# Will this change to a Trainium2 kernel pass its check?

The kernel runs 3 model parts in a row (wan, longf, mobilellm) on the 8 cores of one Trainium2 chip. It is written with Tile and Bass and kept as a source tree under src/, which a build step joins into one file. The check builds it, runs it in the instruction-level simulator with the race detector on, and compares the outputs with a reference. The source before the change passes.

## The change

~~~diff
--- a/src/wan/mod.py
+++ b/src/wan/mod.py
@@ -43,6 +43,8 @@
     nc, sb, vecs = kit.nc, kit.sb, kit.bank16(6)[:, 0:93]
     s.dve.after(s.pe, s.pe.did(nc.tensor.transpose(vecs, sb["vec_rows"][:, :], sb["ident"][0:93, 0:93])))
     s.dve.did(nc.vector.tensor_copy(sb["vecs"][:], vecs))
+    s.dve.after(s.dve)
+    s.dve.did(nc.vector.tensor_scalar(out=sb["vecs"][:, 12:24], in0=sb["vecs"][:, 12:24], scalar1=1.0, scalar2=None, op0=ALU.add))
     s.finish(s.dve, sb["vecs"], kit.ps[3])
     s.finish(s.pe, sb["vec_rows"], sb["ident"])
 def first(kit, s):
@@ -60,11 +62,10 @@
     return gather(kit, [rows(kit, "mod_a")], "R p f -> S (R p) f")
 def apply_first(kit, s, psum):
     nc, sb = kit.nc, kit.sb
-    add_up(kit, s, sb["mod_a_rows"][:, 0, :], psum)
-    s.dve.after(s.pe)
-    s.dve.did(nc.vector.tensor_tensor(out=sb["mod"][:, 0:24], in0=psum, in1=sb["vecs"][:, 0:24], op=ALU.add))
-    s.dve.after(s.dve)
-    return s.dve.did(nc.vector.tensor_scalar(out=sb["mod"][:, 12:24], in0=sb["mod"][:, 12:24], scalar1=1.0, scalar2=None, op0=ALU.add))
+    nc.tensor.matmul(psum, lhsT=sb["mod_a_rows"][:, 0, :], rhs=sb["halves"][:], start=True, stop=False)
+    s.act.after(s.pe, s.pe.did(nc.tensor.matmul(psum, lhsT=sb["ident_f"][:], rhs=sb["vecs"][:, 0:24], start=False, stop=True)))
+    s.finish(s.pe, sb["vecs"])
+    return s.act.did(nc.scalar.activation(sb["mod"][:, 0:24], psum, ACT.Copy))
 def second(kit, s, cols, half):
     partial(kit, s, ["w_mod_b0", "w_mod_b1", "w_mod_b2"], 1, range(12 * half, 12 * half + 12), cols, half == 1)
 def second_out(kit, s, cols, psum):
--- a/src/wan/norm.py
+++ b/src/wan/norm.py
@@ -14,92 +14,88 @@
         s.load("load_d", kit.sb[name], half(kit.sb[name], kit.ins[f"wan_{name}"], pid % 2, 0, 4), engine)
 def tile(kit, i):
     return kit.sb[f"x_half{i // 2}"][:, i % 2, :]
+class Measure:
+    def __init__(self, kit, s):
+        self.kit, self.s, self.roots = kit, s, {}
+        self.st = [kit.sb["ln_stat"][:, 21 * i:21 * i + 21] for i in range(C.TILES)]
+    def look(self, i):
+        for c in range(3):
+            stats(self.s, tile(self.kit, i), self.st[i], c, 3)
+        self.seen = moments(self.s, self.st[i], 3)
+        return self.seen
+    def root(self, i, seen):
+        self.s.act.after(self.s.dve, seen)
+        self.roots[i] = rsqrt(self.s, self.st[i][:, 20:21], self.st[i][:, 19:20], "eps6")
+    def divide(self, i):
+        self.s.dve.after(self.s.act, self.roots[i])
+        normalize(self.s, tile(self.kit, i), tile(self.kit, i), self.st[i][:, 18:19], self.st[i][:, 20:21])
+    def divide_by_act(self, i):
+        nc, (act, dve), mean, rstd = self.kit.nc, (self.s.act, self.s.dve), self.st[i][:, 18:19], self.st[i][:, 20:21]
+        dve.after(act, self.roots[i])
+        act.after(dve, dve.did(nc.vector.tensor_scalar(out=mean, in0=mean, scalar1=rstd, scalar2=-1.0, op0=ALU.mult, op1=ALU.mult)))
+        act.did(nc.scalar.activation(tile(self.kit, i), tile(self.kit, i), ACT.Identity, scale=rstd, bias=mean))
 def measure(kit):
     nc, sb = kit.nc, kit.sb
     with mod.spread_first(kit):
         with section(kit, "wan modulation a, norm") as s:
-            act, dve = s.act, s.dve
-            st = [sb["ln_stat"][:, 21 * i:21 * i + 21] for i in range(C.TILES)]
-            ends = {}
-            def look(i, other=None):
-                for c in range(3):
-                    stats(s, tile(kit, i), st[i], c, 3)
-                    if c == 0 and other is not None:
-                        mean, rstd = st[other][:, 18:19], st[other][:, 20:21]
-                        dve.after(act, ends[other])
-                        act.after(dve, dve.did(nc.vector.tensor_scalar(out=mean, in0=mean, scalar1=rstd, scalar2=-1.0, op0=ALU.mult, op1=ALU.mult)))
-                        act.did(nc.scalar.activation(tile(kit, other), tile(kit, other), ACT.Identity, scale=rstd, bias=mean))
-                moments(s, st[i], 3)
-                act.after(dve)
-                rsqrt(s, st[i][:, 20:21], st[i][:, 19:20], "eps6")
-                ends[i] = act.n
-            def divide(i):
-                dve.after(act, ends[i])
-                normalize(s, tile(kit, i), tile(kit, i), st[i][:, 18:19], st[i][:, 20:21])
+            x = Measure(kit, s)
             mod.condition(kit, s)
             nc.scalar.preload_act_table_set(EXP_SET)
             warm(kit, s, 2, 8)
-            look(0)
-            look(1, 0)
+            x.root(0, x.look(0))
+            seen = x.look(1)
+            x.divide_by_act(0)
+            x.root(1, seen)
             mod.vectors(kit, s)
             mod.first(kit, s)
-            s.sp.after(dve)
+            s.sp.after(s.dve)
             s.prefetch(2)
             load_rope(kit, s, nc.sync, kit.pid_sp)
             s.load("load_b", sb["mem"], [(sb["mem"][:], kit.ins["wan_mem"][:, :])])
             consts.load_pick(kit, s, nc.sync, kit.pid_sp)
-            look(2, 1)
-            s.finish(act, sb["x_half0"])
-            look(3)
-            divide(2)
-            divide(3)
-            s.finish(dve, sb["x_half1"])
-            s.finish(act, sb["ln_stat"], sb["eps6"])
+            x.divide_by_act(1)
+            s.finish(s.dve, sb["ln_stat"])
+            s.finish(s.act, sb["x_half0"], sb["ln_stat"], sb["eps6"])
             s.finish(s.pe, sb["heat"], kit.ps[1])
 class Turned:
     def __init__(self, kit, s):
-        self.kit, self.s, self.turned, self.emptied = kit, s, {}, {}
+        self.kit, self.s, self.turned, self.emptied, self.free = kit, s, {}, {}, {}
     def begin(self):
         kit, s = self.kit, self.s
-        warm(kit, s, 4, 14)
+        warm(kit, s, 4, 8)
         ready = mod.apply_first(kit, s, kit.bank(7)[:, 0:24])
-        s.act.after(s.dve, ready)
-        s.dve.after(s.dve, ready)
-        s.refill(s.dve, ready, "w_cq1")
+        self.free[7] = (s.act, ready)
+        s.refill(s.act, ready, "w_cq1")
+        return ready
+    def bank(self, b, k):
+        return 4 + k % 4 if b else k % 8
     def psum(self, b, k):
-        return self.kit.bank16(4 * b + k % 4)[:, 0:256]
+        return self.kit.bank16(self.bank(b, k))[:, 0:256]
     def turn(self, b, k):
         kit, pe = self.kit, self.s.pe
-        if k >= 4:
-            pe.after(*self.emptied[b, k - 4])
+        if self.bank(b, k) in self.free:
+            pe.after(*self.free[self.bank(b, k)])
         for a in range(2):
             last = kit.nc.tensor.transpose(self.psum(b, k)[:, a * 128:(a + 1) * 128], tile(kit, 2 * b + a)[:, k * 128:(k + 1) * 128], kit.sb["ident"][:])
         self.turned[b, k] = pe.did(last)
-    def modulate(self, b, k):
-        nc, sb, line, p = self.kit.nc, self.kit.sb, self.s.act if (k % 5 in (0, 2) if b else k < 8) else self.s.dve, self.psum(b, k)
+    def modulate(self, b, k, line):
+        nc, sb, p = self.kit.nc, self.kit.sb, self.psum(b, k)
         scale, shift, out = sb["mod"][:, 12 + k:13 + k], sb["mod"][:, k:k + 1], sb[f"h_t{b}"][:, k, :]
         line.after(self.s.pe, self.turned[b, k])
         if line is self.s.dve:
             n = line.did(nc.vector.tensor_scalar(out=out, in0=p, scalar1=scale, scalar2=shift, op0=ALU.mult, op1=ALU.add))
         else:
             n = line.did(nc.scalar.activation(out, p, ACT.Identity, scale=scale, bias=shift))
-        self.emptied[b, k] = (line, n)
-        self.s.touch(line, 4 * b + k % 4)
-    def run(self, b, ahead, step):
-        for k in range(C.KT + ahead):
-            if k < C.KT:
-                self.turn(b, k)
-                step()
-            if k >= ahead:
-                self.modulate(b, k - ahead)
+        self.emptied[b, k] = self.free[self.bank(b, k)] = (line, n)
+        self.s.touch(line, self.bank(b, k))
     def wait(self, b):
         for line in (self.s.act, self.s.dve):
             self.s.pe.after(line, max(n for (tiles, _), (by, n) in self.emptied.items() if tiles == b and by is line))
     def finish(self):
         s, sb = self.s, self.kit.sb
-        s.finish(s.pe, sb["x_half0"], sb["x_half1"], sb["ident"], sb["halves"], sb["mod_a_rows"], sb["heat"])
-        s.finish(s.dve, sb["mod"], sb["vecs"], sb["h_t0"], sb["h_t1"])
-        s.finish(s.act, sb["h_t0"], sb["h_t1"])
+        s.finish(s.pe, sb["x_half0"], sb["x_half1"], sb["ident"], sb["ident_f"], sb["halves"], sb["mod_a_rows"], sb["heat"])
+        s.finish(s.dve, sb["mod"], sb["h_t0"], sb["h_t1"], sb["x_half1"], sb["ln_stat"])
+        s.finish(s.act, sb["mod"], sb["h_t0"], sb["h_t1"], sb["ln_stat"], sb["eps6"])
 def rope_tables(kit, s):
     nc, sb = kit.nc, kit.sb
     for a in range(2):
--- a/src/wan/plan.py
+++ b/src/wan/plan.py
@@ -14,7 +14,7 @@
     ("brow", [128, D], BF, "w_attn", "w_cq"), ("brow_g", [128, 768], BF, "w_mod", "w_qkv"),
     ("g_q", [128, G], BF, "w_mod", "w_qkv"), ("g_k", [128, G], BF, "w_mod", "w_qkv"), ("g_ck", [128, G], BF, "w_mod", "w_qkv"),
     ("g_cq", [128, D], BF, "w_attn", "w_cq"),
-    *((f"x_half{j}", [128, 2, D], BF, "w_mod", "w_q") for j in range(2)), ("ln_stat", [128, 84], F32, "w_mod", "w_ln"), *((f"h_t{b}", [128, KT, 256], BF, "w_q", "w_qkv") for b in range(2)),
+    *((f"x_half{j}", [128, 2, D], BF, "w_mod", "w_q") for j in range(2)), ("ln_stat", [128, 84], F32, "w_mod", "w_q"), *((f"h_t{b}", [128, KT, 256], BF, "w_q", "w_qkv") for b in range(2)),
     ("cos", [128, TILES, 64], BF, "w_mod", "w_q"), ("sin", [128, TILES, 64], BF, "w_mod", "w_q"),
     ("cos2", [128, TILES, 64, 2], BF, "w_q", "w_qkv"), ("sin2", [128, TILES, 64, 2], BF, "w_q", "w_qkv"),
     ("raw", [128, 2, G], BF, "w_q", "w_qkv"), ("rope_a", [128, 2, G], BF, "w_q", "w_qkv"), ("rope_b", [128, 2, G], BF, "w_q", "w_qkv"),
--- a/src/wan/qkv.py
+++ b/src/wan/qkv.py
@@ -5,6 +5,7 @@
 from src.wan import config as C, memkv, mod, norm
 from src.wan.bias import bias_row
 QUERIES, KEYS = 0, 1
+BY_ACT = 7
 def project(kit, s, name, i, psum, step=lambda k: None):
     w = [s.weights(f"w_{name}{j}") for j in range(2)] if i == 0 else [kit.stream.get(f"w_{name}{j}") for j in range(2)]
     if name != "v":
@@ -53,13 +54,29 @@
     s.finish(s.dve, sb["raw"], sb["rope_a"], sb["rope_b"], sb["rot"], sb[gain], sb["cos2"], sb["sin2"])
 def queries(kit):
     with section(kit, "wan queries") as s:
-        tiles, at, left = norm.Turned(kit, s), [kit.bank(i)[:, 0:C.G] for i in range(C.TILES)], iter(range(C.KT))
+        tiles, x, at, left = norm.Turned(kit, s), norm.Measure(kit, s), [kit.bank(i)[:, 0:C.G] for i in range(C.TILES)], iter(range(C.KT))
+        act, dve = s.act, s.dve
         def turn(k):
             if k % 2 == 0 and (j := next(left, None)) is not None:
                 tiles.turn(1, j)
-                tiles.modulate(1, j)
-        tiles.begin()
-        tiles.run(0, 3, lambda: None)
+                tiles.modulate(1, j, act if j % 5 in (0, 2) else dve)
+        seen = [x.look(i) for i in (2, 3)]
+        ready = tiles.begin()
+        act.after(act, ready)
+        for k in range(8):
+            tiles.turn(0, k)
+        for k in range(BY_ACT):
+            tiles.modulate(0, k, act)
+            if k in (2, 4):
+                x.root(1 + k // 2, seen[k // 2 - 1])
+        for k in range(8, C.KT):
+            tiles.turn(0, k)
+        dve.after(act, ready)
+        for k in range(BY_ACT, C.KT):
+            tiles.modulate(0, k, dve)
+        for i in (2, 3):
+            x.divide(i)
+        s.pe.after(dve)
         for _ in range(2):
             turn(0)
         tiles.wait(0)
~~~

## Review

The diff moves the LayerNorm of tiles 2 and 3 from the section named "wan modulation a, norm" into wan queries, and lets ln_stat live until w_q. What does the unchanged src/wan/norm.py say about the old order of measure, Turned and the imports that the new class Measure uses?

~~~text
$ cat -n src/wan/norm.py | sed -n '1,80p'
1	from src.common import consts
2	from src.common.base import ACT, ALU, EXP_SET
3	from src.common.lines import section
4	from src.common.norms import moments, normalize, rsqrt, stats
5	from src.common.warm import warm
6	from src.wan import config as C, mod
7	from src.wan.tokens import half
8	def load(kit, s, piece, *queues):
9	    x = kit.sb[f"x_half{piece}"]
10	    for i, (engine, pid) in enumerate(queues):
11	        s.load(f"load_x{piece}", x, half(x, kit.ins["wan_x"], pid % 2, 2 * piece, 2)[i::len(queues)], engine)
12	def load_rope(kit, s, engine, pid):
13	    for name in ("cos", "sin"):
14	        s.load("load_d", kit.sb[name], half(kit.sb[name], kit.ins[f"wan_{name}"], pid % 2, 0, 4), engine)
15	def tile(kit, i):
16	    return kit.sb[f"x_half{i // 2}"][:, i % 2, :]
17	def measure(kit):
18	    nc, sb = kit.nc, kit.sb
19	    with mod.spread_first(kit):
20	        with section(kit, "wan modulation a, norm") as s:
21	            act, dve = s.act, s.dve
22	            st = [sb["ln_stat"][:, 21 * i:21 * i + 21] for i in range(C.TILES)]
23	            ends = {}
24	            def look(i, other=None):
25	                for c in range(3):
26	                    stats(s, tile(kit, i), st[i], c, 3)
27	                    if c == 0 and other is not None:
28	                        mean, rstd = st[other][:, 18:19], st[other][:, 20:21]
29	                        dve.after(act, ends[other])
30	                        act.after(dve, dve.did(nc.vector.tensor_scalar(out=mean, in0=mean, scalar1=rstd, scalar2=-1.0, op0=ALU.mult, op1=ALU.mult)))
31	                        act.did(nc.scalar.activation(tile(kit, other), tile(kit, other), ACT.Identity, scale=rstd, bias=mean))
32	                moments(s, st[i], 3)
33	                act.after(dve)
34	                rsqrt(s, st[i][:, 20:21], st[i][:, 19:20], "eps6")
35	                ends[i] = act.n
36	            def divide(i):
37	                dve.after(act, ends[i])
38	                normalize(s, tile(kit, i), tile(kit, i), st[i][:, 18:19], st[i][:, 20:21])
39	            mod.condition(kit, s)
40	            nc.scalar.preload_act_table_set(EXP_SET)
41	            warm(kit, s, 2, 8)
42	            look(0)
43	            look(1, 0)
44	            mod.vectors(kit, s)
45	            mod.first(kit, s)
46	            s.sp.after(dve)
47	            s.prefetch(2)
48	            load_rope(kit, s, nc.sync, kit.pid_sp)
49	            s.load("load_b", sb["mem"], [(sb["mem"][:], kit.ins["wan_mem"][:, :])])
50	            consts.load_pick(kit, s, nc.sync, kit.pid_sp)
51	            look(2, 1)
52	            s.finish(act, sb["x_half0"])
53	            look(3)
54	            divide(2)
55	            divide(3)
56	            s.finish(dve, sb["x_half1"])
57	            s.finish(act, sb["ln_stat"], sb["eps6"])
58	            s.finish(s.pe, sb["heat"], kit.ps[1])
59	class Turned:
60	    def __init__(self, kit, s):
61	        self.kit, self.s, self.turned, self.emptied = kit, s, {}, {}
62	    def begin(self):
63	        kit, s = self.kit, self.s
64	        warm(kit, s, 4, 14)
65	        ready = mod.apply_first(kit, s, kit.bank(7)[:, 0:24])
66	        s.act.after(s.dve, ready)
67	        s.dve.after(s.dve, ready)
68	        s.refill(s.dve, ready, "w_cq1")
69	    def psum(self, b, k):
70	        return self.kit.bank16(4 * b + k % 4)[:, 0:256]
71	    def turn(self, b, k):
72	        kit, pe = self.kit, self.s.pe
73	        if k >= 4:
74	            pe.after(*self.emptied[b, k - 4])
75	        for a in range(2):
76	            last = kit.nc.tensor.transpose(self.psum(b, k)[:, a * 128:(a + 1) * 128], tile(kit, 2 * b + a)[:, k * 128:(k + 1) * 128], kit.sb["ident"][:])
77	        self.turned[b, k] = pe.did(last)
78	    def modulate(self, b, k):
79	        nc, sb, line, p = self.kit.nc, self.kit.sb, self.s.act if (k % 5 in (0, 2) if b else k < 8) else self.s.dve, self.psum(b, k)
80	        scale, shift, out = sb["mod"][:, 12 + k:13 + k], sb["mod"][:, k:k + 1], sb[f"h_t{b}"][:, k, :]
~~~

The old measure looked at and divided all four tiles in one section and ended x_half1 on dve. Line 4 imports moments, normalize, rsqrt and stats from src/common/norms.py. Which of them wait on a load, which return a count that Measure.look and Measure.root can use, and where do they wait on the same engine?

~~~text
$ cat -n src/common/norms.py | sed -n '1,60p'
1	from src.common.base import ACT, ALU
2	def rsqrt(s, out, x, eps, scale=1.0):
3	    act = s.act
4	    act.did(act.engine.activation(out, x, ACT.Ln, bias=s.kit.sb[eps][0:x.shape[0], :], scale=scale))
5	    act.after(act)
6	    return act.did(act.engine.activation(out, out, ACT.Exp, scale=-0.5))
7	def rsqrt_once(s, out, x, eps, scale=1.0):
8	    return s.act.did(s.act.engine.activation(out, x, ACT.Abs_reciprocal_sqrt, bias=s.kit.sb[eps][0:x.shape[0], :], scale=scale))
9	def stats(s, x, st, c, chunks):
10	    n = x.shape[1] // chunks
11	    return s.dve.did(s.dve.engine.bn_stats(out=st[:, 6 * c:6 * c + 6], in_=x[:, c * n:(c + 1) * n]))
12	def moments(s, st, chunks):
13	    s.dve.after(s.dve)
14	    end = 6 * chunks
15	    return s.dve.did(s.dve.engine.bn_aggr(out=st[:, end:end + 2], in_=st[:, 0:end].rearrange("p (c s) -> p c s", s=6)))
16	def normalize(s, out, x, mean, rstd):
17	    return s.dve.did(s.dve.engine.tensor_scalar(out=out, in0=x, scalar1=mean, scalar2=rstd, op0=ALU.subtract, op1=ALU.mult))
~~~

Lines 11 to 17 of norms.py show that stats, moments and normalize return a dve count, and lines 2 to 6 that rsqrt returns the act count of its Exp. None of those lines holds an explicit wait for a load. Line 3 of norm.py takes section from src/common/lines.py. What do after, did, finish, refill and touch there order?

~~~text
$ cat -n src/common/lines.py | sed -n '1,80p'
1	from contextlib import contextmanager
2	class Line:
3	    def __init__(self, engine, sem):
4	        self.engine, self.sem, self.n = engine, sem, 0
5	    def did(self, inst, by=1):
6	        inst.then_inc(self.sem, by)
7	        self.n += by
8	        return self.n
9	    def after(self, line, n=None):
10	        self.engine.wait_ge(line.sem, line.n if n is None else n)
11	class Section:
12	    def __init__(self, kit):
13	        nc, sem = kit.nc, kit.sems
14	        self.kit, self.done, self.loaded, self.read, self.groups, self.touched, self.recent = kit, {}, {}, {}, {}, {}, []
15	        self.pe, self.dve, self.act = Line(nc.tensor, sem["pe"]), Line(nc.vector, sem["dve"]), Line(nc.scalar, sem["act"])
16	        self.pool, self.sp = Line(nc.gpsimd, sem["pool"]), Line(nc.sync, sem["sp"])
17	    def finish(self, line, *tensors, n=None):
18	        self.done.setdefault((line.sem, line.n if n is None else n), []).extend(t[:] for t in tensors)
19	    def claim(self, line, *tensors):
20	        line.engine.clobber_nop([line.engine.lower_ap(t[:]) for t in tensors])
21	    def touch(self, line, *banks):
22	        for bank in banks:
23	            self.touched[line.sem, bank // 2] = line.n
24	    def load(self, group, tensor, parts, engine=None, reads=()):
25	        engine = engine or self.kit.nc.sync
26	        sem = self.kit.sems[group]
27	        entry = self.groups.setdefault(group, [sem, 0, []])
28	        for dst, src in parts:
29	            engine.dma_start(out=dst, in_=src).then_inc(sem, 16)
30	            entry[1] += 16
31	        entry[2] += [tensor, *reads]
32	    def weights(self, name, line=None):
33	        stream = self.kit.stream
34	        slot = stream.slot(name)
35	        if slot in self.loaded:
36	            (line or self.pe).engine.wait_ge(stream.sems[slot], self.loaded[slot])
37	        return stream.get(name)
38	    def drop(self, name, line=None, n=None, hold=False):
39	        stream, line = self.kit.stream, line or self.pe
40	        self.read[stream.slot(name)] = (line, line.n if n is None else n)
41	        stream.release(name)
42	        if not hold:
43	            self.refill()
44	    def release(self, name):
45	        self.kit.stream.release(name)
46	    def refill(self, line=None, n=None, upto=None, pace=None):
47	        stream = self.kit.stream
48	        if line:
49	            self.sp.after(line, n)
50	        while (slot := stream.free(upto)) is not None:
51	            if slot in self.read:
52	                self.sp.after(*self.read[slot])
53	            if pace and len(self.recent) >= pace:
54	                self.sp.engine.wait_ge(*self.recent[-pace])
55	            self.loaded[slot] = stream.issue(self.loaded.get(slot, 0))
56	            self.recent.append((stream.sems[slot], self.loaded[slot]))
57	    def prefetch(self, count, engine=None):
58	        stream = self.kit.stream
59	        for _ in range(count):
60	            slot = stream.free(None)
61	            self.loaded[slot] = stream.issue(engine=engine)
62	    def keep(self, *names, line=None):
63	        stream, line = self.kit.stream, line or self.pe
64	        for name in names:
65	            self.read[stream.slot(name)] = (line, line.n)
66	    def close(self):
67	        stream = self.kit.stream
68	        for slot, (line, n) in self.read.items():
69	            if slot not in self.loaded:
70	                self.finish(line, stream.slots[slot], n=n)
71	        for (sem, pair), n in self.touched.items():
72	            self.done.setdefault((sem, n), []).append(self.kit.ps[pair][:])
73	        for line in (self.pe, self.dve, self.act, self.pool, self.sp):
74	            if line.n:
75	                self.done.setdefault((line.sem, line.n), [])
76	        for sem, n, tensors in self.groups.values():
77	            self.done.setdefault((sem, n), []).extend(t[:] for t in tensors)
78	        for slot, n in self.loaded.items():
79	            self.done.setdefault((stream.sems[slot], n), []).append(stream.slots[slot][:])
80	@contextmanager
~~~

The same source lines of norms.py leave the modulation side open: the diff puts the plus-one in mod.vectors and sums in PSUM with ident_f. What does src/wan/mod.py say of the waits and the finish calls around vectors, first and apply_first?

~~~text
$ cat -n src/wan/mod.py | sed -n '1,80p'
1	from src.common.base import ACT, ALU, BF
2	from src.common.exchange import gather
3	from src.common.lines import section
4	from src.wan import config as C
5	def load_cond(kit, s, engine):
6	    s.load("load_l", kit.sb["cond_row"], [(kit.sb["cond_row"][:], kit.ins["wan_cond"][:, :])], engine)
7	def load_vectors(kit, s, engine):
8	    sb, ins = kit.sb, kit.ins
9	    rows, blocks = sb["vec_rows"], lambda x: x.rearrange("(a b) -> a b", b=128)
10	    s.load("load_a", rows, [
11	        (rows[0:72, :], blocks(ins["wan_b_mod"][:])), (rows[72:89, :], blocks(ins["wan_b_up"][0:2176])),
12	        (rows[89:90, :], blocks(ins["wan_b_up"][2112:2240])), (rows[90:93, :], blocks(ins["wan_b_v"][:])),
13	    ], engine)
14	def partial(kit, s, names, per, blocks, psum, last_of_all=True):
15	    views = [s.weights(n) for n in names]
16	    for b in blocks:
17	        for k in range(3):
18	            w = views[k // per][:, k % per, b * 128:b * 128 + 128]
19	            last = kit.nc.tensor.matmul(psum[:, b:b + 1], lhsT=w, rhs=kit.sb["cond"][:, k:k + 1], start=k == 0, stop=k == 2)
20	    s.pe.did(last)
21	    for n in names if last_of_all else ():
22	        s.drop(n, hold=True)
23	def rows_out(kit, s, cols, psum, rows, psum_out):
24	    nc, parts = kit.nc, rows.shape[1]
25	    s.dve.after(s.pe)
26	    s.dve.did(nc.vector.tensor_copy(cols, psum))
27	    s.pe.after(s.dve)
28	    for i in range(parts):
29	        last = nc.tensor.transpose(psum_out[:, 128 * i:128 * i + 128], cols[:, 12 * i:12 * i + 12], kit.sb["ident_f"][:])
30	    s.dve.after(s.pe, s.pe.did(last))
31	    s.dve.did(nc.vector.tensor_copy(rows, psum_out.rearrange("p (a f) -> p a f", a=parts)))
32	def add_up(kit, s, rows, psum):
33	    return s.pe.did(kit.nc.tensor.matmul(psum, lhsT=rows, rhs=kit.sb["halves"][:], start=True, stop=True))
34	def condition(kit, s):
35	    nc, sb, (pe, act), cond = kit.nc, kit.sb, (s.pe, s.act), kit.bank(7)[:, 0:3]
36	    for k in range(3):
37	        last = nc.tensor.matmul(cond[:, k:k + 1], lhsT=sb["cond_row"][0:1, k * 128:k * 128 + 128], rhs=sb["ones_sq"][0:1, 0:1], start=True, stop=True)
38	    act.after(pe, pe.did(last))
39	    act.did(nc.scalar.activation(sb["cond"][:], cond, ACT.Silu))
40	    s.finish(act, kit.ps[3])
41	    s.finish(pe, sb["cond_row"], sb["ones_sq"])
42	def vectors(kit, s):
43	    nc, sb, vecs = kit.nc, kit.sb, kit.bank16(6)[:, 0:93]
44	    s.dve.after(s.pe, s.pe.did(nc.tensor.transpose(vecs, sb["vec_rows"][:, :], sb["ident"][0:93, 0:93])))
45	    s.dve.did(nc.vector.tensor_copy(sb["vecs"][:], vecs))
46	    s.finish(s.dve, sb["vecs"], kit.ps[3])
47	    s.finish(s.pe, sb["vec_rows"], sb["ident"])
48	def first(kit, s):
49	    sb = kit.sb
50	    cols, rows = kit.bank(5)[:, 0:12], kit.bank(4)[0:12, 0:128]
51	    s.pe.after(s.act, 1)
52	    partial(kit, s, ["w_mod_a0", "w_mod_a1"], 2, range(12), cols)
53	    rows_out(kit, s, sb["mod_a"][:], cols, sb["mod_a_row"][:], rows)
54	    s.finish(s.dve, sb["mod_a"], sb["mod_a_row"], kit.ps[2])
55	    s.finish(s.pe, sb["cond"], sb["ident_f"])
56	def rows(kit, name):
57	    flat = lambda x: x[:].rearrange("p a f -> p (a f)")
58	    return flat(kit.sb[f"{name}_rows"]), flat(kit.sb[f"{name}_row"])
59	def spread_first(kit):
60	    return gather(kit, [rows(kit, "mod_a")], "R p f -> S (R p) f")
61	def apply_first(kit, s, psum):
62	    nc, sb = kit.nc, kit.sb
63	    add_up(kit, s, sb["mod_a_rows"][:, 0, :], psum)
64	    s.dve.after(s.pe)
65	    s.dve.did(nc.vector.tensor_tensor(out=sb["mod"][:, 0:24], in0=psum, in1=sb["vecs"][:, 0:24], op=ALU.add))
66	    s.dve.after(s.dve)
67	    return s.dve.did(nc.vector.tensor_scalar(out=sb["mod"][:, 12:24], in0=sb["mod"][:, 12:24], scalar1=1.0, scalar2=None, op0=ALU.add))
68	def second(kit, s, cols, half):
69	    partial(kit, s, ["w_mod_b0", "w_mod_b1", "w_mod_b2"], 1, range(12 * half, 12 * half + 12), cols, half == 1)
70	def second_out(kit, s, cols, psum):
71	    sb = kit.sb
72	    rows_out(kit, s, sb["mod_b"][:], cols, sb["mod_b_row"][:], psum)
73	    s.finish(s.dve, sb["mod_b"], sb["mod_b_row"], kit.ps[2], kit.ps[3])
74	    s.finish(s.pe, sb["cond"], sb["ident_f"])
75	def sums(kit, s):
76	    nc, sb, psum = kit.nc, kit.sb, kit.bank(6)[:, 0:48]
77	    for i in range(2):
78	        add_up(kit, s, sb["mod_b_rows"][:, i, :], psum[:, 24 * i:24 * i + 24])
79	    s.dve.after(s.pe)
80	    order = lambda x, names: x.rearrange(f"p ({names} b) -> p t i b", t=2, i=2)
~~~

lines.py 9 to 23 show that after waits for a count of one line and that finish and touch note a count per semaphore; mod.py 42 to 67 give the old plus-one and the old dve write of mod. One point is open: does the section, from line 80 of lines.py, order x_half1, vecs, ln_stat and eps6 across its edges?

~~~text
$ cat -n src/common/lines.py | sed -n '78,130p'
78	        for slot, n in self.loaded.items():
79	            self.done.setdefault((stream.sems[slot], n), []).append(stream.slots[slot][:])
80	@contextmanager
81	def section(kit, name):
82	    s = Section(kit)
83	    with kit.tc.tile_critical(name=name, done=s.done):
84	        yield s
85	        s.close()
~~~

Lines 80 to 85 show that a section is one tile_critical with a done map and no explicit wait inside, so edges between sections rest on Tile and on that map; what Tile does with an access missing from the map is open. The diff changes ln_stat in src/wan/plan.py. With which dtypes, and until which stage, are vecs, ln_stat and x_half1 placed?

~~~text
$ cat -n src/wan/plan.py | sed -n '1,60p'
1	from src.common.base import BF, F32
2	from src.wan.config import D, G, H, HALF, HEADS, HT, KT, TILES
3	STAGES = ["w_mod", "w_ln", "w_q", "w_qkv", "w_attn", "w_mix", "w_o", "w_cq", "w_cross", "w_co", "w_up", "w_down", "w_out"]
4	BUFFERS = [
5	    ("cond_row", [1, 384], BF, "w_mod", "w_ln"), ("cond", [128, 3], BF, "w_mod", "w_attn"),
6	    ("vec_rows", [93, 128], BF, "w_mod", "w_ln"), ("vecs", [128, 93], F32, "w_mod", "w_up"),
7	    ("mod_a", [128, 12], F32, "w_mod", "w_ln"), ("mod_a_row", [12, 1, 128], F32, "w_mod", "w_q"), ("mod_a_rows", [96, 1, 128], F32, "w_mod", "w_q"),
8	    ("mod_b", [128, 24], F32, "w_qkv", "w_qkv"), ("mod_b_row", [12, 2, 128], F32, "w_qkv", "w_attn"), ("mod_b_rows", [96, 2, 128], F32, "w_qkv", "w_attn"),
9	    ("gate_rows", [12, 2, 128], BF, "w_qkv", "w_attn"),
10	    ("mod", [128, 72], F32, "w_mod", "w_co"),
11	    ("mem", [128, D], BF, "w_mod", "w_qkv"), ("mem_t", [128, KT, 128], BF, "w_qkv", "w_qkv"),
12	    ("mk", [128, G], BF, "w_qkv", "w_qkv"), ("memkv", [128, 6, 128], BF, "w_qkv", "w_o"),
13	    ("memkv_all", [128, 8, 6, 128], BF, "w_qkv", "w_cross"),
14	    ("brow", [128, D], BF, "w_attn", "w_cq"), ("brow_g", [128, 768], BF, "w_mod", "w_qkv"),
15	    ("g_q", [128, G], BF, "w_mod", "w_qkv"), ("g_k", [128, G], BF, "w_mod", "w_qkv"), ("g_ck", [128, G], BF, "w_mod", "w_qkv"),
16	    ("g_cq", [128, D], BF, "w_attn", "w_cq"),
17	    *((f"x_half{j}", [128, 2, D], BF, "w_mod", "w_q") for j in range(2)), ("ln_stat", [128, 84], F32, "w_mod", "w_ln"), *((f"h_t{b}", [128, KT, 256], BF, "w_q", "w_qkv") for b in range(2)),
18	    ("cos", [128, TILES, 64], BF, "w_mod", "w_q"), ("sin", [128, TILES, 64], BF, "w_mod", "w_q"),
19	    ("cos2", [128, TILES, 64, 2], BF, "w_q", "w_qkv"), ("sin2", [128, TILES, 64, 2], BF, "w_q", "w_qkv"),
20	    ("raw", [128, 2, G], BF, "w_q", "w_qkv"), ("rope_a", [128, 2, G], BF, "w_q", "w_qkv"), ("rope_b", [128, 2, G], BF, "w_q", "w_qkv"),
21	    ("rot", [128, 2, TILES, G], BF, "w_q", "w_qkv"), ("square", [128, 512], BF, "w_q", "w_cq"),
22	    ("ssq", [128, 9], F32, "w_q", "w_qkv"), ("sum_row", [9, 128], F32, "w_qkv", "w_qkv"), ("sum_rows", [72, 128], F32, "w_qkv", "w_qkv"),
23	    ("rstd", [128, 9], F32, "w_qkv", "w_qkv"), ("stat", [128, 64], F32, "w_o", "w_co"),
24	    ("diag8", [128, 8, 128], BF, "w_qkv", "w_qkv"), ("diag4", [128, 4, 128], BF, "w_o", "w_cross"), ("diag_m", [128, 128], BF, "w_qkv", "w_qkv"),
25	    *((f"k_{o}{h}", [128, 512], BF, "w_qkv", "w_attn") for h in range(HEADS) for o in ("own", "oth")),
26	    ("v_own", [128, TILES, G], BF, "w_qkv", "w_attn"), ("v_oth", [128, TILES, G], BF, "w_qkv", "w_attn"),
27	    *((f"q_t{h}", [128, 512], BF, "w_qkv", "w_attn") for h in range(HEADS)),
28	    ("prob_wide", [128, 3, 1024], BF, "w_attn", "w_attn"), ("prob_t_wide", [128, 3, 1024], BF, "w_attn", "w_attn"),
29	    ("diag", [128, 3, 2, 128], BF, "w_attn", "m_attn"), ("att_stat", [128, 24], F32, "w_attn", "m_attn"),
30	    *((f"mix{h}", [128, 8, 64], BF, "w_attn", "w_mix") for h in range(3)), *((f"mix_all{h}", [128, 8, 64], BF, "w_attn", "w_o") for h in range(3)),
31	    ("x_own", [128, D], BF, "w_attn", "w_o"), ("gate2", [128, D], BF, "w_attn", "w_o"), ("gate5", [128, D], BF, "w_attn", "l_o"),
32	    ("x1", [128, D], F32, "w_o", "w_up"), ("b_co", [128, D], BF, "w_attn", "w_o"), ("b_down", [128, D], BF, "w_up", "w_up"), ("x1_b", [128, D], BF, "w_o", "w_o"), *((f"x1_t{c}", [128, 4, 128], BF, "w_o", "w_cq") for c in range(3)),
33	    ("q2", [128, D], BF, "w_o", "w_cq"), *((f"q2_t{c}", [128, 4, 128], BF, "w_o", "w_cross") for c in range(3)), ("cq", [128, 4], F32, "w_o", "w_cross"),
34	    ("p2", [128, H, 256], BF, "w_o", "w_cross"), ("p2_t", [128, 2 * H, 128], BF, "w_o", "w_cross"),
35	    *((f"cmix{c}", [128, 4, 128], BF, "w_o", "w_co") for c in range(3)), ("x2", [128, D], F32, "w_co", "l_o"),
36	    ("x2_h", [128, D], BF, "w_co", "w_co"), *((f"h2{o}{c}", [128, 4, 128], BF, "w_co", "w_up") for c in range(3) for o in ("", "_oth")),
37	    ("hid", [128, HT, 256], BF, "w_up", "l_o"), ("x2g", [128, 384], F32, "w_down", "l_o"),
38	    *((f"part{i}{o}", [128, HALF], BF, "w_down", "l_o") for i in range(2) for o in ("", "_oth")),
39	    *((f"y0_{h}", [128, HALF], BF, "w_down", "l_down") for h in ("lo", "hi")),
40	]
~~~

plan.py line 6 gives vecs as F32 from w_mod to w_up, line 17 gives x_half1 as BF until w_q and ln_stat until w_ln before the change, beside h_t from w_q. Not shown there: eps6, ident_f and halves. Who else reads vecs, and which code turns BUFFERS and STAGES into addresses?

~~~text
$ grep -rnE 'eps6|\bident_f\b|"halves"|\[?"vecs"|ln_stat|BUFFERS|STAGES|"?x_half1|def (place|stage|enter|leave|free|bank|bank16)\b' src
src/wan/norm.py:22:            st = [sb["ln_stat"][:, 21 * i:21 * i + 21] for i in range(C.TILES)]
src/wan/norm.py:34:                rsqrt(s, st[i][:, 20:21], st[i][:, 19:20], "eps6")
src/wan/norm.py:56:            s.finish(dve, sb["x_half1"])
src/wan/norm.py:57:            s.finish(act, sb["ln_stat"], sb["eps6"])
src/wan/norm.py:100:        s.finish(s.pe, sb["x_half0"], sb["x_half1"], sb["ident"], sb["halves"], sb["mod_a_rows"], sb["heat"])
src/wan/norm.py:101:        s.finish(s.dve, sb["mod"], sb["vecs"], sb["h_t0"], sb["h_t1"])
src/wan/query.py:41:    scaled = rsqrt(s, total, total, "eps6", 1.0 / C.D)
src/wan/query.py:53:    s.finish(act, sb["square"], sb["eps6"])
src/wan/cross_output.py:37:            rsqrt(s, st[:, 20:21], st[:, 19:20], "eps6")
src/wan/cross_output.py:59:            s.finish(act, sb["eps6"])
src/wan/plan.py:3:STAGES = ["w_mod", "w_ln", "w_q", "w_qkv", "w_attn", "w_mix", "w_o", "w_cq", "w_cross", "w_co", "w_up", "w_down", "w_out"]
src/wan/plan.py:4:BUFFERS = [
src/wan/plan.py:6:    ("vec_rows", [93, 128], BF, "w_mod", "w_ln"), ("vecs", [128, 93], F32, "w_mod", "w_up"),
src/wan/plan.py:17:    *((f"x_half{j}", [128, 2, D], BF, "w_mod", "w_q") for j in range(2)), ("ln_stat", [128, 84], F32, "w_mod", "w_ln"), *((f"h_t{b}", [128, KT, 256], BF, "w_q", "w_qkv") for b in range(2)),
src/wan/mod.py:29:        last = nc.tensor.transpose(psum_out[:, 128 * i:128 * i + 128], cols[:, 12 * i:12 * i + 12], kit.sb["ident_f"][:])
src/wan/mod.py:33:    return s.pe.did(kit.nc.tensor.matmul(psum, lhsT=rows, rhs=kit.sb["halves"][:], start=True, stop=True))
src/wan/mod.py:45:    s.dve.did(nc.vector.tensor_copy(sb["vecs"][:], vecs))
src/wan/mod.py:46:    s.finish(s.dve, sb["vecs"], kit.ps[3])
src/wan/mod.py:55:    s.finish(s.pe, sb["cond"], sb["ident_f"])
src/wan/mod.py:65:    s.dve.did(nc.vector.tensor_tensor(out=sb["mod"][:, 0:24], in0=psum, in1=sb["vecs"][:, 0:24], op=ALU.add))
src/wan/mod.py:74:    s.finish(s.pe, sb["cond"], sb["ident_f"])
src/wan/mod.py:82:        out=order(sb["mod"][:, 24:72], "t i"), in0=order(psum, "i t"), in1=order(sb["vecs"][:, 24:72], "t i"), op=ALU.add))
src/wan/mod.py:83:    s.finish(s.pe, sb["halves"], sb["mod_b_rows"])
src/wan/mod.py:87:        last = kit.nc.tensor.transpose(kit.bank(7)[0:12, 128 * a:128 * a + 128], kit.sb["mod"][:, at:at + 12], kit.sb["ident_f"][:])
src/wan/mod.py:95:    s.finish(s.pe, sb["mod"], sb["ident_f"])
src/wan/up.py:46:            freed[m] = act.did(nc.scalar.activation(sb["hid"][rows, m, :], kit.bank(m % 8)[rows, 0:256], ACT.Gelu_apprx_tanh, bias=sb["vecs"][rows, 72 + m:73 + m]))
src/wan/up.py:50:        s.finish(act, sb["hid"], sb["vecs"], *kit.ps)
src/wan/attention.py:14:            out=sb[f"mix{h}"][:, 2 * i:2 * i + 2, :], in0=o.rearrange("p (r j) -> p r j", r=2), scalar1=sb["vecs"][:, 90 + h:91 + h], scalar2=None, op0=ALU.add))
src/wan/attention.py:42:            s.finish(s.dve, sb["vecs"])
src/wan/qkv.py:87:            s.dve.after(s.pe, s.pe.did(nc.tensor.transpose(p, sb["ssq"][:], sb["ident_f"][:])))
src/wan/qkv.py:92:            s.finish(s.pe, sb["ssq"], sb["ident_f"], sb["ident"])
src/wan/qkv.py:129:            dve.after(act, rsqrt(s, sb["rstd"][:], psum, "eps6", 1.0 / C.D))
src/wan/qkv.py:144:            s.finish(act, sb["memkv"], sb["eps6"])
src/mobilellm/output.py:51:            s.finish(pe, sb["m_mix_a_all"], sb["m_mix_b_all"], sb["m_yo"], sb["m_x1"], sb["m_sq"], sb["m_xg"], sb["ident"], sb["ident_f"], sb["ones_sq"], sb["heat"], *kit.ps)
src/mobilellm/project.py:23:            last = kit.nc.tensor.matmul(p[64 * b:64 * b + 64, :], lhsT=kit.sb["m_r_all"][:], rhs=kit.sb["ident_f"][0:8, b:8:2], start=True, stop=True)
src/mobilellm/project.py:91:        s.finish(s.pe, sb["m_r_all"], sb["ident_f"], sb["m_xt"], sb["m_wqkv"], sb["m_rot"])
src/mobilellm/plan.py:3:STAGES = ["m_in", "m_qkv", "m_attn", "m_o", "m_up", "m_down", "m_out"]
src/mobilellm/plan.py:4:BUFFERS = [
src/mobilellm/up.py:30:        norm = rsqrt(s, sb["m_norm"][:], kit.bank(4)[:, 0:128], "eps6", 1.0 / C.D)
src/mobilellm/up.py:50:        s.finish(act, sb["m_gate"], sb["m_sg"], sb["m_norm"], sb["l_vecs"], sb["eps6"], sb["m_xr"], kit.ps[2])
(59 lines in all)
~~~

Those lines show that vecs is read from column 24, 72 or 90 up in the printed wan readers besides mod's apply_first, so 12:24 seems unshared; 19 of 59 lines were cut, and the placer is not among the printed ones. lines.py 83 names tile_critical. What does the library say an entry to it waits for, and what does an access missing from done cost?

~~~text
$ grep -rnE 'tile_critical|def _critical|done=|done_map' lib/concourse
(library or docs, not printed)
~~~

The grep pointed to lib/concourse/tile_rust.pyi line 849 for the tile_critical stub and to other passages of kernels that enter a section. What does the stub from line 849 say about entry and about the done map?

~~~text
$ cat -n lib/concourse/tile_rust.pyi | sed -n '849,925p'
(library or docs, not printed)
~~~

The stub at line 849 gives only the signature, so it decides neither the entry wait nor the done map. Those rules are still open for the dve reads of x_half1 and the pe read of vecs in wan queries. Which lines of docs/ state the rule for the done argument of a critical section?

~~~text
$ grep -rnE 'done=|`done`|tile_critical.*(done|wait|entry|exit|sem)|clobber_nop' docs
(library or docs, not printed)
~~~

The grep pointed to docs/trainium-docs/programming-models/02-tile.md, lines 135 to 182, as the rules for done: values count from the section entry, and a left-out written tensor has its own rule. What do those lines order for a tensor another section wrote and for a tensor only read?

~~~text
$ cat -n docs/trainium-docs/programming-models/02-tile.md | sed -n '135,184p'
(library or docs, not printed)
~~~

Lines 147 to 168 of 02-tile.md show that with done= Tile holds a body instruction until earlier work on its tensors is finished, and makes later code that depends on what the body does with a listed tile wait for the value of that tile. That orders the accesses to x_half1 and vecs in wan queries behind earlier work on them. Two points stay open: how the stages place ln_stat beside w_q buffers, and where qkv calls tiles.wait and tiles.finish. Which lines show both, and the dtypes of halves and ident_f?

~~~text
$ grep -rnE '\.BUFFERS|\.STAGES|STAGES\.|in BUFFERS|stage\(|"w_ln"\)|tiles\.|norm\.measure|queries\(|\("(eps6|halves|ident_f)"' src
src/wan/plan.py:5:    ("cond_row", [1, 384], BF, "w_mod", "w_ln"), ("cond", [128, 3], BF, "w_mod", "w_attn"),
src/wan/plan.py:6:    ("vec_rows", [93, 128], BF, "w_mod", "w_ln"), ("vecs", [128, 93], F32, "w_mod", "w_up"),
src/wan/plan.py:7:    ("mod_a", [128, 12], F32, "w_mod", "w_ln"), ("mod_a_row", [12, 1, 128], F32, "w_mod", "w_q"), ("mod_a_rows", [96, 1, 128], F32, "w_mod", "w_q"),
src/wan/plan.py:17:    *((f"x_half{j}", [128, 2, D], BF, "w_mod", "w_q") for j in range(2)), ("ln_stat", [128, 84], F32, "w_mod", "w_ln"), *((f"h_t{b}", [128, KT, 256], BF, "w_q", "w_qkv") for b in range(2)),
src/wan/qkv.py:54:def queries(kit):
src/wan/qkv.py:59:                tiles.turn(1, j)
src/wan/qkv.py:60:                tiles.modulate(1, j)
src/wan/qkv.py:61:        tiles.begin()
src/wan/qkv.py:62:        tiles.run(0, 3, lambda: None)
src/wan/qkv.py:65:        tiles.wait(0)
src/wan/qkv.py:68:        tiles.finish()
src/wan/qkv.py:72:        tiles.wait(1)
src/mobilellm/attend.py:40:    return Unit(made, store if end else None, (lambda: (s.act, tiles.stored[i])) if h == 0 else None)
src/mobilellm/attend.py:46:            tiles.begin()
src/mobilellm/attend.py:47:            pipe = Attend(kit, s, [unit(kit, s, tiles, n) for n in range(len(UNITS))], "m", lambda n: UNITS[n][1], [(2, 1)] * 2, banks=(0, 1), step=tiles.step)
src/mobilellm/attend.py:49:            tiles.finish()
src/schedule.py:16:FIRST, LAST = w_plan.STAGES[0], m_plan.STAGES[-1]
src/schedule.py:37:    norm.measure(kit)
src/schedule.py:38:    qkv.queries(kit)
src/schedule.py:91:        rows = [(*r, FIRST, LAST) for r in consts.ROWS] + w_plan.BUFFERS + l_plan.BUFFERS + m_plan.BUFFERS
src/schedule.py:92:        kit.sb = Arena(ctx, nc, rows, landing.GROUPS, w_plan.STAGES + l_plan.STAGES + m_plan.STAGES)
src/common/consts.py:5:    ("ident", [128, 128], BF), ("ident_f", [128, 128], F32), ("ones_sq", [128, 128], BF),
src/common/consts.py:6:    ("eps6", [128, 1], F32), ("eps5", [128, 1], F32), ("pick", [72, 9], F32), ("halves", [96, 24], F32), ("heat", [128, 512], BF), ("lower", [128, 128], BF), ("upper", [128, 128], BF),
src/common/consts.py:28:        fills = (("heat", 0.5), ("ident", 1.0), ("ident_f", 1.0), ("lower", 0.0), ("upper", 0.0), ("ones_sq", 1.0), ("eps6", 1e-6), ("eps5", 1e-5))
src/common/consts.py:31:            ("ident", ALU.is_equal, 1, 0.0), ("ident_f", ALU.is_equal, 1, 0.0), ("lower", ALU.is_ge, 1, NEG), ("upper", ALU.is_ge, -1, NEG),
~~~

The last grep shows schedule.py lines 91 and 92 giving each BUFFERS row with its stage interval to one Arena, and consts.py lines 5 and 6 giving ident_f and halves as F32; qkv.py lines 58 to 72 were shown in part. The Arena code was not read, so the room for ln_stat stays open, with a likely answer. Does the check agree that the kernel passes?

## Verdict

1. The change moves the norm of tiles 2 and 3 into wan queries, folds the plus-one into vecs, adds vecs in PSUM and spreads transposes over eight banks.
2. Old order: norm.py 22-58 ended x_half1 on dve in measure. Now bn_stats in queries is its first reader; lines 147-153 of 02-tile.md make Tile hold the body's instructions behind earlier work on it, and finish lists x_half1, ln_stat and eps6.
3. Inside queries, root waits for the count from moments (norms.py 12-15), divide for the Exp count (norms.py 2-6), and s.pe.after(dve) follows both divides before the first turn of tiles 2 and 3.
4. PSUM: bank 7 waits for ready through free; turns 8 to 11 reuse banks 0 to 3 after act modulates 0 to 3, issued earlier. No cycle appears: act waits in roots for dve looks issued before begin.
5. Modulation: vecs, ident_f, halves and mod_a_rows are F32; columns 12:24 get plus one before finish lists vecs; the other printed wan readers start at 24, 72 or 90. dve and act both wait for ready before reading mod. On the printed lines the modulation is closed.
6. ln_stat: 84 F32 columns now last through w_q; its interval is in plan.py 17 and goes to Arena (schedule.py 91-92). Arena was not read: open, but 336 bytes likely fit.
7. The weightiest risk is x_half1 read before normalisation; step 3 orders it. Outcome: passes.

Forecast: passes.

## The check

~~~text
tile_stack_wan_longf_mobilellm.py: 49 modules, 2657 lines
Relative error of output 0 in the simulator: 2.553e-03
Relative error of output 1 in the simulator: 5.174e-03
Relative error of output 2 in the simulator: 6.191e-03
1 passed
~~~

## What the pass rests on

The check passed with relative errors of 2.553e-03, 5.174e-03 and 6.191e-03, so the ln_stat room left open holds. The hazard put first was PE reading x_half1 before dve has divided it. In the changed src/wan/qkv.py from line 54, what besides s.pe.after(dve) stands between the two divides and the transposes of tiles 2 and 3?

~~~text
$ cat -n src/wan/qkv.py | sed -n '52,100p'
52	    s.finish(s.pe, sb["h_t0"], sb["h_t1"], sb["ones_sq"], sb["brow_g"])
53	    s.finish(s.act, sb["square"], sb["ssq"])
54	    s.finish(s.dve, sb["raw"], sb["rope_a"], sb["rope_b"], sb["rot"], sb[gain], sb["cos2"], sb["sin2"])
55	def queries(kit):
56	    with section(kit, "wan queries") as s:
57	        tiles, x, at, left = norm.Turned(kit, s), norm.Measure(kit, s), [kit.bank(i)[:, 0:C.G] for i in range(C.TILES)], iter(range(C.KT))
58	        act, dve = s.act, s.dve
59	        def turn(k):
60	            if k % 2 == 0 and (j := next(left, None)) is not None:
61	                tiles.turn(1, j)
62	                tiles.modulate(1, j, act if j % 5 in (0, 2) else dve)
63	        seen = [x.look(i) for i in (2, 3)]
64	        ready = tiles.begin()
65	        act.after(act, ready)
66	        for k in range(8):
67	            tiles.turn(0, k)
68	        for k in range(BY_ACT):
69	            tiles.modulate(0, k, act)
70	            if k in (2, 4):
71	                x.root(1 + k // 2, seen[k // 2 - 1])
72	        for k in range(8, C.KT):
73	            tiles.turn(0, k)
74	        dve.after(act, ready)
75	        for k in range(BY_ACT, C.KT):
76	            tiles.modulate(0, k, dve)
77	        for i in (2, 3):
78	            x.divide(i)
79	        s.pe.after(dve)
80	        for _ in range(2):
81	            turn(0)
82	        tiles.wait(0)
83	        project(kit, s, "q", 0, at[0], turn)
84	        project(kit, s, "q", 1, at[1], turn)
85	        tiles.finish()
86	        norm.rope_tables(kit, s)
87	        rotate(kit, s, QUERIES, 0, at[0], "g_q", s.pe.n - 1)
88	        rotate(kit, s, QUERIES, 1, at[1], "g_q")
89	        tiles.wait(1)
90	        for i in range(2, C.TILES):
91	            project(kit, s, "q", i, at[i])
92	            rotate(kit, s, QUERIES, i, at[i], "g_q")
93	        rotated_all(kit, s, "g_q")
94	def keys(kit):
95	    nc, sb = kit.nc, kit.sb
96	    with gather(kit, [(sb["sum_rows"][:], sb["sum_row"][:]), mod.rows(kit, "mod_b")], "R p f -> S (R p) f"):
97	        with section(kit, "wan keys") as s:
98	            ready = memkv.turn_memory(kit, s)
99	            rotated(kit, s, "k", KEYS, "g_k")
100	            memkv.keys(kit, s, kit.bank(7)[:, 0:C.G], ready)
~~~

Line 79 stands between divides and transposes; lines 80 to 82 add waits on act counts of modulates 4 and 5 and, in tiles.wait(0), on the dve count of modulate 11, issued at lines 75 and 76 ahead of the divides. Does the run report unordered access to x_half1 when line 79 alone is taken away?

Line 79 of src/wan/qkv.py makes PE wait for the count of both in-place divides of x_half1 on dve. Without it, turns 0 and 1 of tiles 2 and 3 wait through free on act's modulates 4 and 5, and tiles.wait(0) waits for dve's modulate 11, which precedes the divides. Turns 0 to 4 of these tiles then read x_half1 with nothing that orders them behind the dve writes. The kernel should fail as a data race on x_half1.

~~~diff
--- a/src/wan/qkv.py
+++ b/src/wan/qkv.py
@@ -76,7 +76,6 @@
             tiles.modulate(0, k, dve)
         for i in (2, 3):
             x.divide(i)
-        s.pe.after(dve)
         for _ in range(2):
             turn(0)
         tiles.wait(0)
~~~

data race: the race detector likely stops the run with a RaceCondition between a PE transpose that reads x_half1 and the dve tensor_scalar of normalize that writes it, in the section wan queries.

~~~text
tile_stack_wan_longf_mobilellm.py: 49 modules, 2656 lines
E   concourse.bass_interp.WorkerRaceCondition: Worker process crashed during simulation: 1 (exit code 1), 2 (exit code 1), 3 (exit code 1), 4 (exit code 1), 5 (exit code 1), 6 (exit code 1), 7 (exit code 1), 8 (exit code 1)
E   Worker 1 raised bass_rust.RaceCondition: Single-core race (core 0)
E   WRITE(timed_kernel/x_half1_159) without proper synchronization with prior op READ(timed_kernel/x_half1_159) which is PE instruction #84, but this WRITE is only synchronized with PE instructions through #83.
E   Prior Instruction I-623 :  PE Matmult wait:S[load_x1]>=96 out=[dt.bfloat16@ps2_set:[[2048, 128], [1, 128]]] in=[dt.bfloat16@timed_kernel/ident_141_set:[[128, 128], [1, 128]], dt.bfloat16@timed_kernel/x_half1_159_set:[[3072, 128], [1, 128]]] start_tensor_calc=True stop_tensor_calc=True is_transpose=True tile_size=(128, 128) tile_position=(0, 0)  layer=timed_kernel
E   Current Instruction I-619 : DVE TensorScalarPtr wait:S[act]>=13 out=[dt.bfloat16@timed_kernel/x_half1_159_set:[[3072, 128], [1, 1536]]] in=[dt.bfloat16@timed_kernel/x_half1_159_set:[[3072, 128], [1, 1536]], dt.float32@timed_kernel/ln_stat_276_set+60:[[84, 128], [1, 1]], dt.float32@timed_kernel/ln_stat_276_set+62:[[84, 128], [1, 1]]] op0=AluOpType.subtract reverse0=False op1=AluOpType.mult reverse1=False apply_transpose=False is_tensor_scalar_addr=False is_scalar_tensor_tensor=False is_tensor_tensor_scan=False negate_second_output=False  update:S[dve]++1 layer=timed_kernel
E   Prior READ AP: PhysicalAccessPattern(ap=[[3072, 128], [1, 128]], offset=0, dtype=dt.bfloat16, dynamic_ap_info=None, memref='timed_kernel/x_half1_159', memsetref='timed_kernel/x_half1_159_set', shape_register=None, bass_ap=None)
E   Current WRITE AP: PhysicalAccessPattern(ap=[[3072, 128], [1, 1536]], offset=0, dtype=dt.bfloat16, dynamic_ap_info=None, memref='timed_kernel/x_half1_159', memsetref='timed_kernel/x_half1_159_set', shape_register=None, bass_ap=None)
E   Shadow view of prior READ:252
E   Shadow view of current WRITE:276
E   Prior Instruction Traceback:
E     File "test_sim_stack_wan_longf_mobilellm.py", line 1161, in test_tile_stack_wan_longf_mobilellm
E       _rtest()
E     File "test_sim_stack_wan_longf_mobilellm.py", line 867, in test_tile_stack_wan_longf_mobilellm
E       _ret = tile_stack_wan_longf_mobilellm_kernel(tc, ins, outs)
E     File "src/main.py:7, in tile_stack_wan_longf_mobilellm_kernel
E       schedule__run(tc, ins, outs)
E     File "src/schedule.py:99, in schedule__run
E       schedule__wan_layer(kit, y0)
E     File "src/schedule.py:38, in schedule__wan_layer
E       wan_qkv__queries(kit)
E     File "src/wan/qkv.py:80, in wan_qkv__queries
E       turn(0)
E     File "src/wan/qkv.py:61, in turn
E       tiles.turn(1, j)
E     File "src/wan/norm.py:79, in turn
E       last = kit.nc.tensor.transpose(self.psum(b, k)[:, a * 128:(a + 1) * 128], wan_norm__tile(kit, 2 * b + a)[:, k * 128:(k + 1) * 128], kit.sb["ident"][:])
E   Current Instruction Traceback:
E     File "test_sim_stack_wan_longf_mobilellm.py", line 1161, in test_tile_stack_wan_longf_mobilellm
E       _rtest()
E     File "test_sim_stack_wan_longf_mobilellm.py", line 867, in test_tile_stack_wan_longf_mobilellm
E       _ret = tile_stack_wan_longf_mobilellm_kernel(tc, ins, outs)
E     File "src/main.py:7, in tile_stack_wan_longf_mobilellm_kernel
E       schedule__run(tc, ins, outs)
E     File "src/schedule.py:99, in schedule__run
E       schedule__wan_layer(kit, y0)
E     File "src/schedule.py:38, in schedule__wan_layer
E       wan_qkv__queries(kit)
E     File "src/wan/qkv.py:78, in wan_qkv__queries
E       x.divide(i)
E     File "src/wan/norm.py:31, in divide
...
E     File "src/common/norms.py:17, in common_norms__normalize
E       return s.dve.did(s.dve.engine.tensor_scalar(out=out, in0=x, scalar1=mean, scalar2=rstd, op0=common_base__ALU.subtract, op1=common_base__ALU.mult))
E   caused by RuntimeError: in instruction I-619: OpDebugInfo(OpDebugInfoData { op_name: None, tensorizer_id: None, filename: Some("tile_stack_wan_longf_mobilellm.py"), lineno: Some(700), bass_funcname: Some("common_norms__normalize"), kernel_name: Some("test_tile_stack_wan_longf_mobilellm:timed_kernel"), 
E   (The other workers' errors are in this exception's `raised`, and on stderr.)
1 failed
~~~

## Why

In wan queries, dve now divides tiles 2 and 3 in x_half1 in place (src/wan/qkv.py lines 77-78) and PE transposes them afterwards; s.pe.after(dve) at line 79 makes PE wait on the dve semaphore for both divides. With that line alone removed, the run stopped with RaceCondition: normalize's write to x_half1 was not ordered with the read by the first of these transposes. The runs do not isolate the wait for PSUM bank 7, the plus-one in vecs or the longer stay of ln_stat. The kernel passed where the divides stood in an earlier section that listed x_half1 at a dve count, as before the change, or where PE waited for their dve count within the section, and failed where PE's remaining waits left the first transpose of x_half1 unordered with a divide.

Read before the verdict: src/wan/norm.py:1-80, src/common/norms.py:1-60, src/common/lines.py:1-80, src/wan/mod.py:1-80, src/common/lines.py:78-130, src/wan/plan.py:1-60, lib/concourse/tile_rust.pyi:849-925, docs/trainium-docs/programming-models/02-tile.md:135-184.
